# Will this change to a Trainium2 kernel pass its check?

The kernel runs 3 model parts in a row (mamba780, stable3, mt5d) on the 8 cores of one Trainium2 chip. It is written with Tile and Bass and kept as a source tree under src/, which a build step joins into one file. The check builds it, runs it in the instruction-level simulator with the race detector on, and compares the outputs with a reference. The source before the change passes.

## The change

~~~diff
--- a/src/mamba780/outproj.py
+++ b/src/mamba780/outproj.py
@@ -5,7 +5,7 @@
 from src.mamba780.config import CC, D, EPS, INNER, OUT, PARTS, T
 from src.stable3.config import FIRST
 PAIR = 2 * OUT
-WARM = 20
+WARM = 28
 def open_exchange(k):
     return exchange.Exchange(k, k["m_all"][:].bitcast(F32), exchange.SWAP)
 def shares(k, swap):
@@ -22,7 +22,7 @@
     pe.warm(k, 4, k["m_mg"][:].rearrange("p c t -> p (c t)"), WARM)
 def project(k):
     nc, every, total = k.nc, k["m_all"], k["m_rms"][:]
-    nc.vector.tensor_reduce(out=total, in_=every[:].bitcast(F32)[:, :, OUT // 2], axis=AX.X, op=ALU.add)
+    k.stream.hold(nc.vector.tensor_reduce(out=total, in_=every[:].bitcast(F32)[:, :, OUT // 2], axis=AX.X, op=ALU.add))
     inverse_root(k, total, total, 1.0 / INNER, EPS)
     ps = k.bank(0, (T, OUT), F32, "m_ps_out")
     pe.chain(k, ps[:], [(k["ident"][:], every[:, r, :OUT]) for r in range(8)])
--- a/src/mt5d/attention.py
+++ b/src/mt5d/attention.py
@@ -1,38 +1,40 @@
 from src.common import exchange, pe
 from src.common.base import ALU, F32, FN, P, ds
 from src.mt5d.config import CH, D, E, GROUPS, HALF, HEADS, KC, SCALE, T
-WARM = 60
+WARM = 75
 def heads(k, bank, weight, ht, name):
     ps = k.bank(bank, (E, HEADS, T), F32, name)
     for h in range(HEADS):
         pe.chain(k, ps[:, h, :], [(weight[:, c, h * E : (h + 1) * E], ht[:, c, :]) for c in range(KC)])
     return ps
-def soften(k, soft, h, s, p, axis):
-    nc = k.nc
-    top, total, inverse = (soft[:, n, h : h + 1] for n in range(3))
-    nc.vector.tensor_reduce(out=top, in_=s, axis=axis, op=ALU.max)
-    nc.vector.tensor_scalar(out=top, in0=top, scalar1=-SCALE, scalar2=None, op0=ALU.mult)
-    nc.scalar.activation(out=p, in_=s, func=FN.Exp, scale=SCALE, bias=top, accum_out=total)
-    nc.vector.reciprocal(out=inverse, in_=total)
-    nc.vector.tensor_scalar(out=p, in0=p, scalar1=inverse, scalar2=None, op0=ALU.mult)
+def peak(k, soft, part, s, axis):
+    top = soft[:, 0, part]
+    k.nc.vector.tensor_reduce(out=top, in_=s, axis=axis, op=ALU.max)
+    k.nc.vector.tensor_scalar(out=top, in0=top, scalar1=-SCALE, scalar2=None, op0=ALU.mult)
+def rise(k, soft, h, s, p):
+    k.nc.scalar.activation(out=p, in_=s, func=FN.Exp, scale=SCALE, bias=soft[:, 0, h : h + 1], accum_out=soft[:, 1, h : h + 1])
+def level(k, soft, h, p):
+    inverse = soft[:, 2, h : h + 1]
+    k.nc.vector.reciprocal(out=inverse, in_=soft[:, 1, h : h + 1])
+    k.nc.vector.tensor_scalar(out=p, in0=p, scalar1=inverse, scalar2=None, op0=ALU.mult)
 def send(k, ps, every):
     mix = k["t_mix"]
     k.nc.vector.tensor_copy(mix[:].unsqueeze(1), ps[:, ds(k.pid("vector") % 2, 1), :])
     exchange.gather(k, every[:], mix[:])
-    pe.warm(k, 3, mix[:], WARM)
+    pe.warm(k, 6, mix[:], WARM)
 def mixed(k, ps, h, terms):
     rows, n = (slice(E * h, E * h + E), 0) if h < 2 else (slice(0, P), 1)
     pe.chain(k, ps[rows, n, :], terms)
 def columns(h):
     return slice(E * h, E * h + E) if h < 2 else slice(2 * E, 4 * E)
 def project(k, every, weight, x, out):
-    ps = k.bank(0, (T, 2, 512), F32, "t_ps_o")
     for half in range(2):
         part = slice(half * HALF, (half + 1) * HALF)
+        ps = k.bank(half, (T, HALF), F32, "t_ps_o")
         terms = []
         for g in range(GROUPS):
             for s, rows in enumerate((P, CH - P)):
                 terms.append((every[:rows, 2 * g + s, :], weight[:rows, g, s, part]))
-        pe.chain(k, ps[:, half, :HALF], terms)
-    k.nc.vector.tensor_tensor(out=out.rearrange("t (a n) -> t a n", a=2), in0=ps[:, :, :HALF], in1=x.rearrange("t (a n) -> t a n", a=2), op=ALU.add)
+        pe.chain(k, ps[:], terms)
+        k.nc.vector.tensor_tensor(out=out[:, part], in0=ps[:], in1=x[:, part], op=ALU.add)
 
--- a/src/mt5d/cross.py
+++ b/src/mt5d/cross.py
@@ -1,25 +1,31 @@
 from src.common import pe
 from src.common.base import AX, BF16, F32, P
 from src.mt5d import attention, norm
-from src.mt5d.config import E, HEADS, M, MC, T
+from src.mt5d.config import HEADS, M, MC, T
 def run(k):
-    nc = k.nc
-    norm.scaled(k, k["t_x1"][:], "cross")
+    nc, x = k.nc, k["t_x1"][:]
+    norm.scaled(k, x, "cross")
     ht = norm.turned(k, "cross", 1)
     q = attention.heads(k, 6, k["t_wcq"], ht, "t_ps_cq")
     nc.scalar.copy(k["t_q_cross"][:], q[:])
-    mix = k.bank(5, (P, 2, T), F32, "t_ps_cmix")
+    soft, s = k["t_soft_cross"], {}
     for h in range(HEADS):
-        s = k.bank(2 * (h % 2), (T, 2, 512), F32, "t_ps_cs")
+        s[h] = k.bank(2 * h, (T, 2, 512), F32, "t_ps_cs")
         for half in range(2):
-            pe.chain(k, s[:, half, : M // 2], [(k["t_q_cross"][:, h, :], k["t_ck"][:, h, half * M // 2 : (half + 1) * M // 2])])
-        p = k["t_cp"][:, h, :]
-        attention.soften(k, k["t_soft_cross"], h, s[:, :, : M // 2], p.rearrange("t (a r) -> t a r", a=2), AX.XY)
-        pt = k.bank(4, (P, MC, T), BF16, "t_ps_cpt")
+            pe.chain(k, s[h][:, half, : M // 2], [(k["t_q_cross"][:, h, :], k["t_ck"][:, h, half * M // 2 : (half + 1) * M // 2])])
+        attention.peak(k, soft, slice(h, h + 1), s[h][:, :, : M // 2], AX.XY)
+    p = [k["t_cp"][:, h, :] for h in range(HEADS)]
+    for h in range(HEADS):
+        attention.rise(k, soft, h, s[h][:, :, : M // 2], p[h].rearrange("t (a r) -> t a r", a=2))
+    mix = k.bank(0, (P, 2, T), F32, "t_ps_cmix")
+    for h in range(HEADS):
+        attention.level(k, soft, h, p[h])
+        pt = k.bank(6 + h % 2, (P, MC, T), BF16, "t_ps_cpt")
         for n in range(MC):
-            pe.flip(k, pt[:, n, :], p[:, n * P : (n + 1) * P])
-        nc.vector.tensor_copy(k["t_cpt"][:, h], pt[:])
+            pe.flip(k, pt[:, n, :], p[h][:, n * P : (n + 1) * P])
+        copy = nc.vector.tensor_copy if h < 2 else nc.scalar.copy
+        copy(k["t_cpt"][:, h], pt[:])
         attention.mixed(k, mix, h, [(k["t_cv"][:, c, attention.columns(h)], k["t_cpt"][:, h, c, :]) for c in range(MC)])
     attention.send(k, mix, k["t_all_cross"])
-    attention.project(k, k["t_all_cross"], k["t_wco"], k["t_x1"][:], k["t_x2"][:])
+    attention.project(k, k["t_all_cross"], k["t_wco"], x, k["t_x2"][:])
 
--- a/src/mt5d/ffn.py
+++ b/src/mt5d/ffn.py
@@ -18,12 +18,10 @@
     every = k["t_hall"]
     exchange.gather(k, every[:], k["t_hid"][:])
     pe.warm(k, 4, k["t_hid"][:], WARM)
-    ps = k.bank(0, (T, 2, 512), F32, "t_ps_down")
     for half in range(2):
         part = slice(half * HALF, (half + 1) * HALF)
-        terms = [(every[:, r, j * T : (j + 1) * T], k[f"t_wd{r // 4}"][:, FC * (r % 4) + j, part]) for r in range(8) for j in range(FC)]
-        pe.chain(k, ps[:, half, :HALF], terms)
-    out = k["t_out"][:].rearrange("t (a n) -> t a n", a=2)
-    nc.vector.tensor_tensor(out=out, in0=ps[:, :, :HALF], in1=k["t_x2"][:].rearrange("t (a n) -> t a n", a=2), op=ALU.add)
-    nc.sync.dma_start(out=k.outs[2][:, :], in_=k["t_out"][:])
+        ps = k.bank(half, (T, HALF), F32, "t_ps_down")
+        pe.chain(k, ps[:], [(every[:, r, j * T : (j + 1) * T], k[f"t_wd{r // 4}"][:, FC * (r % 4) + j, part]) for r in range(8) for j in range(FC)])
+        nc.vector.tensor_tensor(out=k["t_out"][:, part], in0=ps[:], in1=k["t_x2"][:, part], op=ALU.add)
+        nc.sync.dma_start(out=k.outs[2][:, part], in_=k["t_out"][:, part])
 
--- a/src/mt5d/plan.py
+++ b/src/mt5d/plan.py
@@ -1,21 +1,21 @@
 from src.common.base import BF16, F32, P, at
 from src.mt5d.config import CH, D, E, FC, FF, GROUPS, HEADS, KC, M, MC, T
 ROWS = [
-    ("t_mem", (P, MC, D), BF16, "stable_out", "mt5_self"),
-    ("t_wck", (P, KC, CH), BF16, "mt5_self", "mt5_self"),
-    ("t_wcv", (P, KC, CH), BF16, "mt5_self", "mt5_self"),
+    ("t_mem", (P, MC, D), BF16, "stable_t2", "stable_out"),
+    ("t_wck", (P, KC, CH), BF16, "stable_t2", "stable_out"),
+    ("t_wcv", (P, KC, CH), BF16, "stable_t2", "stable_out"),
     ("t_g", (P, 3, KC), BF16, "stable_t2", "mt5_self"),
-    ("t_wq", (P, KC, CH), BF16, "stable_out", "mt5_self"),
-    ("t_wk", (P, KC, CH), BF16, "stable_out", "mt5_self"),
-    ("t_wv", (P, KC, CH), BF16, "stable_out", "mt5_self"),
+    ("t_wq", (P, KC, CH), BF16, "stable_t2", "mt5_self"),
+    ("t_wk", (P, KC, CH), BF16, "stable_t2", "mt5_self"),
+    ("t_wv", (P, KC, CH), BF16, "stable_t2", "mt5_self"),
     ("t_wo", (P, GROUPS, 2, D), BF16, "mt5_self", "mt5_self"),
     ("t_wcq", (P, KC, CH), BF16, "mt5_self", "mt5_cross"),
     ("t_wco", (P, GROUPS, 2, D), BF16, "mt5_cross", "mt5_cross"),
     ("t_wg", (P, KC, FF), BF16, "mt5_cross", "mt5_ffn"),
     ("t_wu", (P, KC, FF), BF16, "mt5_cross", "mt5_ffn"),
     *((f"t_wd{n}", (P, 4 * FC, D), BF16, ("mt5_cross", "mt5_ffn")[n], "mt5_ffn") for n in range(2)),
-    ("t_memT", (P, KC, MC, P), BF16, "mt5_self", "mt5_self"),
-    ("t_ck", (E, HEADS, M), BF16, "mt5_self", "mt5_cross"),
+    ("t_memT", (P, KC, MC, P), BF16, "stable_t2", "stable_out"),
+    ("t_ck", (E, HEADS, M), BF16, "stable_t2", "mt5_cross"),
     ("t_cv", (P, MC, 4 * E), BF16, "stable_t2", "mt5_cross"),
     ("t_gain", (P, 3, KC), F32, "stable_t2", "mt5_ffn"),
     ("t_mix", (P, T), BF16, "stable_t2", "mt5_cross"),
@@ -44,10 +44,8 @@
     def one(source):
         return [(at[:], source)]
     yield "t_g", [(at[:, n], i[f"g_{name}"][:].rearrange("(p c) -> p c", p=P)) for n, name in enumerate("acm")]
-    for n in ("q", "k", "v"):
-        yield f"t_w{n}", one(by_feature(f"w_{n}"))
     yield "t_mem", one(i["mem"][:, :].rearrange("(p c) n -> p c n", p=P))
-    for n in ("ck", "cv"):
+    for n in ("ck", "cv", "q", "k", "v"):
         yield f"t_w{n}", one(by_feature(f"w_{n}"))
     for n in ("o", "cq", "co"):
         if n[-1] == "o":
--- a/src/mt5d/selfattn.py
+++ b/src/mt5d/selfattn.py
@@ -1,13 +1,11 @@
 from src.common import pe
 from src.common.base import ALU, AX, BF16, F32, P, spread
-from src.mt5d import attention, memory, norm
-from src.mt5d.config import CH, D, E, HEADS, KC, MC, T
+from src.mt5d import attention, norm
+from src.mt5d.config import CH, D, HEADS, KC, T
 def run(k):
     nc = k.nc
     x = k["s_every"][:].rearrange("t r n -> t (r n)")[:, :D]
     norm.scaled(k, x, "self")
-    for n in range(MC):
-        memory.transpose(k, n)
     ht = norm.turned(k, "self", 0)
     q = attention.heads(k, 0, k["t_wq"], ht, "t_ps_q")
     nc.scalar.copy(k["t_q_self"][:], q[:])
@@ -16,24 +14,23 @@
     s = k.bank(3, (T, HEADS, T), F32, "t_ps_s")
     for h in range(HEADS):
         pe.chain(k, s[:, h, :], [(k["t_q_self"][:, h, :], k["t_k"][:, h, :])])
-    nc.vector.tensor_tensor(out=k["t_s"][:], in0=s[:], in1=spread(k["causal"][:], 1, HEADS), op=ALU.add)
     v = k.bank(2, (T, CH), F32, "t_ps_v")
     pe.chain(k, v[:], [(ht[:, c, :], k["t_wv"][:, c, :]) for c in range(KC)])
     nc.scalar.copy(k["t_v"][:, :CH], v[:])
+    soft = k["t_soft_self"]
+    nc.vector.tensor_tensor(out=k["t_s"][:], in0=s[:], in1=spread(k["causal"][:], 1, HEADS), op=ALU.add)
+    attention.peak(k, soft, slice(0, HEADS), k["t_s"][:], AX.X)
     for h in range(HEADS):
-        attention.soften(k, k["t_soft_self"], h, k["t_s"][:, h, :], k["t_p"][:, h, :], AX.X)
+        attention.rise(k, soft, h, k["t_s"][:, h, :], k["t_p"][:, h, :])
+    nc.vector.reciprocal(out=soft[:, 2], in_=soft[:, 1])
+    nc.vector.tensor_tensor(out=k["t_p"][:], in0=k["t_p"][:], in1=spread(soft[:, 2], 2, T), op=ALU.mult)
     pt = k.bank(4, (T, HEADS, T), BF16, "t_ps_pt")
     mix = k.bank(5, (P, 2, T), F32, "t_ps_mix")
-    memory.keys(k, 0)
     for h in range(HEADS):
         pe.flip(k, pt[:, h, :], k["t_p"][:, h, :])
     nc.vector.tensor_copy(k["t_pt"][:], pt[:])
     for h in range(HEADS):
         attention.mixed(k, mix, h, [(k["t_v"][:, attention.columns(h)], k["t_pt"][:, h, :])])
     attention.send(k, mix, k["t_all_self"])
-    for h in range(1, HEADS):
-        memory.keys(k, h)
-    for n in range(MC):
-        memory.values(k, n)
     attention.project(k, k["t_all_self"], k["t_wo"], x, k["t_x1"][:])
 
--- a/src/schedule.py
+++ b/src/schedule.py
@@ -4,7 +4,9 @@
 from src.mamba780 import mix as mamba_mix
 from src.mamba780 import norm as mamba_norm
 from src.mamba780 import outproj as mamba_out
+from src.mt5d import config as mt5_config
 from src.mt5d import cross, ffn, memory, selfattn
+from src.mt5d.config import MC
 from src.stable3 import norm as stable_norm
 from src.stable3 import outproj as stable_out
 from src.stable3 import qkv, scores, values
@@ -47,48 +49,68 @@
     mamba_out.project(k)
     k.enter("mamba_hand")
     mamba_out.hand_over(k, k["s_y0"])
+def attention(k):
+    half = {}
+    def fold(t, a):
+        half[t, a] = scores.fold(k, a)
+    scores.multiply(k, 0, 0)
+    qkv.project(k, 1)
+    fold(0, 0)
+    scores.multiply(k, 0, 1)
+    qkv.project(k, 2)
+    fold(0, 1)
+    scores.sums(k, 0, 0, half[0, 0])
+    k.enter("stable_t1")
+    scores.multiply(k, 1, 0)
+    new = qkv.pairs(k, 1, 2)
+    scores.sums(k, 0, 1, half[0, 1])
+    qkv.new_scores(k, new)
+    scores.softmax(k, 0)
+    mix = k.bank(7, (P, HEADS * B), F32, "s_ps_mix")
+    for t in range(TILES):
+        if t == 1:
+            k.enter("stable_t2")
+        more = t + 1 < TILES
+        if more:
+            fold(t + 1, 0)
+            scores.multiply(k, t + 1, 1)
+            fold(t + 1, 1)
+            scores.sums(k, t + 1, 0, half[t + 1, 0])
+        values.weights(k, t)
+        values.turn(k, t)
+        if t + 2 < TILES:
+            scores.multiply(k, t + 2, 0)
+        values.mix(k, t, mix)
+        if t == 0:
+            mamba_out.store(k, k["s_y0"])
+        if more:
+            scores.sums(k, t + 1, 1, half[t + 1, 1])
+            scores.softmax(k, t + 1)
+    return mix
 def stable(k):
     stable_norm.vectors(k)
     stable_norm.norm(k)
     k.enter("stable_norm")
-    stable_norm.plain_row(k)
     k.enter("stable_qkv")
     k.enter("stable_pairs")
     qkv.query(k)
+    stable_norm.plain_row(k)
     values.clear_pad(k)
     k.enter("stable_t0")
-    tile = {}
-    def products(t, a):
-        if t < TILES:
-            if a == 0 and t > 0:
-                k.enter(f"stable_t{t}")
-            tile[t, a] = scores.products(k, t, a)
-    def sums(t, a):
-        if t < TILES:
-            scores.sums(k, t, a, tile[t, a])
-    new = qkv.key_and_value(k)
-    products(0, 0)
-    products(0, 1)
-    qkv.new_scores(k, new)
-    sums(0, 0)
-    mix = k.bank(7, (P, HEADS * B), F32, "s_ps_mix")
-    for t in range(TILES):
-        products(t + 1, 0)
-        sums(t, 1)
-        scores.softmax(k, t)
-        values.weights(k, t)
-        products(t + 1, 1)
-        values.turn(k, t)
-        sums(t + 1, 0)
-        values.mix(k, t, mix)
-        if t == 0:
-            mamba_out.store(k, k["s_y0"])
+    mix = attention(k)
     values.finish(k, mix)
     stable_out.send(k)
     memory.prepare(k)
+    for n in range(MC):
+        memory.transpose(k, n)
+    memory.keys(k, 0)
     k.enter("stable_out")
     stable_out.project(k)
     stable_out.hand_over(k)
+    for h in range(1, mt5_config.HEADS):
+        memory.keys(k, h)
+    for n in range(MC):
+        memory.values(k, n)
     stable_out.store(k)
 def mt5(k):
     k.enter("mt5_self")
--- a/src/stable3/norm.py
+++ b/src/stable3/norm.py
@@ -19,7 +19,7 @@
     nc, stat, mean = k.nc, k["s_stat"], k["s_mean"]
     sent = k["s_y0"][:].bitcast(F32)[:, :, OUT // 2 :].rearrange("p r (n s) -> p r n s", n=2)
     parts = stat[:, :16].rearrange("p (r n) s -> p r n s", n=2)
-    nc.vector.tensor_copy(parts, sent)
+    k.stream.hold(nc.vector.tensor_copy(parts, sent))
     nc.vector.tensor_copy(stat[:, 16:], stat[:, :11])
     nc.vector.bn_aggr(out=mean[:, :2], in_=stat[:])
     inverse_root(k, mean[:, 2:3], mean[:, 1:2], 1.0, EPS)
--- a/src/stable3/plan.py
+++ b/src/stable3/plan.py
@@ -1,28 +1,28 @@
 from src.common.base import BF16, F32, P, at
 from src.mamba780.config import SLOT
 from src.stable3.config import B, BLOCK, CH, D, E, FILLED, GROUP, HALF, HEADS, KC, S, TILES, TURN, WIDE
-SHORT, LONG = 256, 2560
+LONG = 2560
 ROWS = [
     ("s_y0", (B, 8, SLOT), BF16, "mamba_hand", "stable_t1"),
     ("s_x2", (B, D), BF16, "stable_norm", "stable_out"),
     ("s_g", (2 * KC, P), BF16, "boot", "stable_norm"),
     ("s_turn", (1, 2 * TURN), BF16, "boot", "stable_norm"),
     ("s_wq", (P, KC, CH), BF16, "boot", "stable_pairs"),
-    ("s_wk", (P, KC, CH), BF16, "mamba_mix", "stable_t0"),
-    ("s_wv", (P, KC, CH), BF16, "mamba_mix", "stable_t0"),
-    *((f"s_k{t}{a}", (P, HALF, E), BF16, "boot" if t == 0 else "mamba_hand", f"stable_t{t}") for t in range(TILES) for a in range(2)),
-    *((f"s_v{t}{a}", (P, FILLED), BF16, "mamba_hand" if t < 2 else "stable_t1", f"stable_t{t}") for t in range(TILES) for a in range(2)),
+    ("s_wk", (P, KC, CH), BF16, "mamba_hand", "stable_t1"),
+    ("s_wv", (P, KC, CH), BF16, "stable_norm", "stable_t1"),
+    *((f"s_k{t}{a}", (P, HALF, E), BF16, "boot" if t == 0 else "stable_norm", f"stable_t{t}") for t in range(TILES) for a in range(2)),
+    *((f"s_v{t}{a}", (P, FILLED), BF16, "stable_norm" if t < 2 else "stable_t1", f"stable_t{t}") for t in range(TILES) for a in range(2)),
     ("s_wo", (E, 32, CH), BF16, "stable_t1", "stable_out"),
     ("s_gb", (P, 2, KC), F32, "mamba_norm", "stable_norm"),
-    ("s_cs", (P, 2, 2 * TURN), F32, "mamba_norm", "stable_t0"),
+    ("s_cs", (P, 2, 2 * TURN), F32, "mamba_norm", "stable_t1"),
     ("s_stat", (B, 27, 6), F32, "mamba_hand", "stable_norm"),
     ("s_mean", (B, 4), F32, "mamba_hand", "stable_norm"),
     ("s_xn", (B, WIDE), BF16, "mamba_hand", "stable_norm"),
-    ("s_ht", (P, KC, B), BF16, "mamba_hand", "stable_t0"),
-    ("s_qkv", (B, 3, CH), BF16, "stable_pairs", "stable_t0"),
-    ("s_rot", (P, 2, TILES, 2 * TURN), F32, "stable_pairs", "stable_t0"),
+    ("s_ht", (P, KC, B), BF16, "mamba_hand", "stable_t1"),
+    ("s_qkv", (B, 3, CH), BF16, "stable_pairs", "stable_t1"),
+    ("s_rot", (P, 2, TILES, 2 * TURN), F32, "stable_pairs", "stable_t1"),
     ("s_q", (P, TILES, E), BF16, "stable_pairs", "stable_t2"),
-    ("s_kn", (P, TILES, E), F32, "stable_t0", "stable_t0"),
+    ("s_kn", (P, TILES, E), F32, "stable_t0", "stable_t1"),
     ("s_vn", (P, TILES, E), F32, "stable_t0", "stable_t2"),
     ("s_new", (P, TILES), F32, "stable_t0", "stable_t2"),
     *((f"s_prod{a}", (P, HALF, E), BF16, "stable_pairs", "stable_t2") for a in range(2)),
@@ -39,10 +39,8 @@
 def loads(k):
     i = k.ins
     past = i["stable3_k_past"].rearrange("b h s e -> (b h) s e").rearrange("(t p) s e -> t p s e", p=P)
-    keys = [(f"s_k{t}{a}", [(at[:], past[t, :, a * HALF : (a + 1) * HALF, :])], SHORT if t == 0 else LONG) for t in range(TILES) for a in range(2)]
-    halves = [slice(n * CH // 2, (n + 1) * CH // 2) for n in range(2)]
-    weight = {n: i[f"stable3_w_{n}"].rearrange("(c p) n -> p c n", p=P) for n in "qkv"}
-    new = [(f"s_w{n}", [(at[:, :, half], weight[n][:, :, half]) for half in halves]) for n in "qkv"]
+    keys = [(f"s_k{t}{a}", [(at[:], past[t, :, a * HALF : (a + 1) * HALF, :])], LONG) for t in range(TILES) for a in range(2)]
+    new = [(f"s_w{n}", [(at[:], i[f"stable3_w_{n}"].rearrange("(c p) n -> p c n", p=P))]) for n in "qkv"]
     past = i["stable3_v_past"].rearrange("b h (p i) e -> (b h p) (i e)", i=GROUP).rearrange("(o p) n -> p o n", p=P)
     values = [(f"s_v{n // 2}{n % 2}", [(at[:], past[:, n * BLOCK : (n + 1) * BLOCK, :])]) for n in range(2 * TILES)]
     yield new[0]
--- a/src/stable3/qkv.py
+++ b/src/stable3/qkv.py
@@ -24,10 +24,6 @@
 def query(k):
     project(k, 0)
     rotate(k, pairs(k, 0, 1)[:, :, 0], k["s_q"])
-def key_and_value(k):
-    project(k, 1)
-    project(k, 2)
-    return pairs(k, 1, 2)
 def new_scores(k, row):
     nc = k.nc
     rotate(k, row[:, :, 0], k["s_kn"])
--- a/src/stable3/scores.py
+++ b/src/stable3/scores.py
@@ -1,12 +1,12 @@
 from src.common import pe
 from src.common.base import ALU, AX, F32, FN, P, spread
 from src.stable3.config import E, GROUP, HALF, RUN, SCALE
-def products(k, t, a):
-    prod, part = k[f"s_prod{a}"], HALF // 2
-    k.nc.vector.tensor_tensor(out=prod[:], in0=k[f"s_k{t}{a}"][:], in1=spread(k["s_q"][:, t, :], 1, HALF), op=ALU.mult)
-    ps = k.bank(2 * a, (P, 2, 512), F32, "s_ps_s")
+def multiply(k, t, a):
+    k.nc.vector.tensor_tensor(out=k[f"s_prod{a}"][:], in0=k[f"s_k{t}{a}"][:], in1=spread(k["s_q"][:, t, :], 1, HALF), op=ALU.mult)
+def fold(k, a):
+    ps, part = k.bank(2 * a, (P, 2, 512), F32, "s_ps_s"), HALF // 2
     for g in range(2):
-        rows = prod[:, g * part : (g + 1) * part]
+        rows = k[f"s_prod{a}"][:, g * part : (g + 1) * part]
         out = ps[:, g, : part * RUN].rearrange("p (s e) -> p s e", e=RUN)
         pe.chain(k, out, [(k["ident"][:], rows[:, :, e : e + RUN]) for e in range(0, E, RUN)])
     return ps
~~~

## Review

The change moves tile life spans, bank numbers and the order of the steps in the stable and mt5 parts. Which files make up src/, so that the placement, stream and bank code can be located?

~~~text
$ wc -l src/*
    1 src/NAME
  206 src/build.py
   49 src/common/arena.py
   22 src/common/base.py
   29 src/common/consts.py
   16 src/common/exchange.py
   16 src/common/kernel.py
    7 src/common/norms.py
   11 src/common/order.py
   12 src/common/pe.py
   25 src/common/stream.py
   26 src/main.py
   24 src/mamba780/config.py
    9 src/mamba780/conv.py
   26 src/mamba780/decay.py
   27 src/mamba780/inproj.py
   28 src/mamba780/mix.py
   37 src/mamba780/norm.py
   41 src/mamba780/outproj.py
   67 src/mamba780/plan.py
   37 src/mt5d/attention.py
   17 src/mt5d/config.py
   24 src/mt5d/cross.py
   28 src/mt5d/ffn.py
   25 src/mt5d/memory.py
   16 src/mt5d/norm.py
   62 src/mt5d/plan.py
   38 src/mt5d/selfattn.py
  106 src/schedule.py
   25 src/stable3/config.py
   47 src/stable3/norm.py
   15 src/stable3/outproj.py
   59 src/stable3/plan.py
   36 src/stable3/qkv.py
   29 src/stable3/scores.py
   29 src/stable3/values.py
 1272 total
~~~

The listing shows 1272 lines, with arena.py, stream.py, order.py, kernel.py, exchange.py and pe.py in src/common holding the shared machinery. What does arena.py say about placement?

~~~text
$ grep -rnE . src/common/arena.py
1:from src.common.base import P, WORD
2:SBUF_BYTES = 212_800
3:ALIGN = 64
4:BANK = 2048
5:BANKS = 8
6:def width(shape, dtype):
7:    n = WORD[dtype]
8:    for s in shape[1:]:
9:        n *= s
10:    return n
11:class Arena:
12:    def __init__(self, tc, stages, rows):
13:        self.tc, self.order = tc, {s: i for i, s in enumerate(stages)}
14:        self.rows = {r[0]: r for r in rows}
15:        assert len(self.rows) == len(rows), "a tile name is used twice"
16:        self.offset = self._place(rows)
17:        self.tiles, self.counts = {}, {}
18:    def _life(self, row):
19:        a, b = self.order[row[3]], self.order[row[4]]
20:        assert a <= b, row
21:        return a, b
22:    def _place(self, rows):
23:        offset, placed = {}, []
24:        for row in sorted(rows, key=lambda r: (-width(r[1], r[2]), self._life(r)[0])):
25:            size = -(-width(row[1], row[2]) // ALIGN) * ALIGN
26:            a, b = self._life(row)
27:            taken = sorted((o, o + s) for o, s, c, d in placed if a <= d and c <= b)
28:            at = 0
29:            for lo, hi in taken:
30:                if at + size <= lo:
31:                    break
32:                at = max(at, hi)
33:            assert at + size <= SBUF_BYTES, f"no room for {row[0]}: {at + size} bytes"
34:            offset[row[0]] = at
35:            placed.append((at, size, a, b))
36:        self.used = max(o + s for o, s, _, _ in placed)
37:        return offset
38:    def open(self, stack):
39:        self.sbuf = stack.enter_context(self.tc.sbuf_pool(name="arena", bufs=1))
40:        self.psum = stack.enter_context(self.tc.psum_pool(name="banks", bufs=1))
(49 lines in all)
~~~

Arena places tiles greedily by width and stage life, asserts 212800 bytes per partition, and opens one SBUF pool and one PSUM pool with bufs=1. What does stream.py hold about stages, holds and loads?

~~~text
$ grep -rnE . src/common/stream.py
1:from src.common.order import follow
2:RING = 14
3:LOADED = 16
4:class Stream:
5:    def __init__(self, k, lists):
6:        self.k, self.waiting = k, [load for loads in lists for load in loads]
7:        self.ring = [k.tc.alloc_semaphore(f"load_{n}") for n in range(RING)]
8:        self.turn, self.held = 0, None
9:    def hold(self, arrived):
10:        self.held = arrived
11:    def start(self, name, pieces, longest=None, queue="sync"):
12:        k, sem = self.k, self.ring[self.turn % RING]
13:        self.turn += 1
14:        tile = k[name]
15:        with k.tc.tile_critical(name=f"load_{name}", done={(sem, LOADED * len(pieces)): [tile[:]]}) as section:
16:            for index, source in pieces:
17:                getattr(k.nc, queue).dma_start(out=tile[index], in_=source, max_dma_last_dim=longest).then_inc(sem, LOADED)
18:        if self.held is not None:
19:            follow(k, section, self.held.ins, "bulk load after a gather")
20:    def reach(self, stage):
21:        order, rows = self.k.arena.order, self.k.arena.rows
22:        now = [load for load in self.waiting if order[rows[load[0]][3]] <= order[stage]]
23:        self.waiting = [load for load in self.waiting if order[rows[load[0]][3]] > order[stage]]
24:        for load in now:
25:            self.start(*load)
~~~

stream.start takes the next of 14 semaphores in turn, opens a tile_critical with a done count of 16 per piece, and orders the load after the held instruction, if one is set. Which tiles of stable3/plan.py do the remaining rows and loads give?

~~~text
$ cat -n src/stable3/plan.py | sed -n '1,59p'
1	from src.common.base import BF16, F32, P, at
2	from src.mamba780.config import SLOT
3	from src.stable3.config import B, BLOCK, CH, D, E, FILLED, GROUP, HALF, HEADS, KC, S, TILES, TURN, WIDE
4	SHORT, LONG = 256, 2560
5	ROWS = [
6	    ("s_y0", (B, 8, SLOT), BF16, "mamba_hand", "stable_t1"),
7	    ("s_x2", (B, D), BF16, "stable_norm", "stable_out"),
8	    ("s_g", (2 * KC, P), BF16, "boot", "stable_norm"),
9	    ("s_turn", (1, 2 * TURN), BF16, "boot", "stable_norm"),
10	    ("s_wq", (P, KC, CH), BF16, "boot", "stable_pairs"),
11	    ("s_wk", (P, KC, CH), BF16, "mamba_mix", "stable_t0"),
12	    ("s_wv", (P, KC, CH), BF16, "mamba_mix", "stable_t0"),
13	    *((f"s_k{t}{a}", (P, HALF, E), BF16, "boot" if t == 0 else "mamba_hand", f"stable_t{t}") for t in range(TILES) for a in range(2)),
14	    *((f"s_v{t}{a}", (P, FILLED), BF16, "mamba_hand" if t < 2 else "stable_t1", f"stable_t{t}") for t in range(TILES) for a in range(2)),
15	    ("s_wo", (E, 32, CH), BF16, "stable_t1", "stable_out"),
16	    ("s_gb", (P, 2, KC), F32, "mamba_norm", "stable_norm"),
17	    ("s_cs", (P, 2, 2 * TURN), F32, "mamba_norm", "stable_t0"),
18	    ("s_stat", (B, 27, 6), F32, "mamba_hand", "stable_norm"),
19	    ("s_mean", (B, 4), F32, "mamba_hand", "stable_norm"),
20	    ("s_xn", (B, WIDE), BF16, "mamba_hand", "stable_norm"),
21	    ("s_ht", (P, KC, B), BF16, "mamba_hand", "stable_t0"),
22	    ("s_qkv", (B, 3, CH), BF16, "stable_pairs", "stable_t0"),
23	    ("s_rot", (P, 2, TILES, 2 * TURN), F32, "stable_pairs", "stable_t0"),
24	    ("s_q", (P, TILES, E), BF16, "stable_pairs", "stable_t2"),
25	    ("s_kn", (P, TILES, E), F32, "stable_t0", "stable_t0"),
26	    ("s_vn", (P, TILES, E), F32, "stable_t0", "stable_t2"),
27	    ("s_new", (P, TILES), F32, "stable_t0", "stable_t2"),
28	    *((f"s_prod{a}", (P, HALF, E), BF16, "stable_pairs", "stable_t2") for a in range(2)),
29	    ("s_s", (P, TILES, S), F32, "stable_t0", "stable_t2"),
30	    ("s_soft", (P, TILES, 8), F32, "stable_t0", "stable_t2"),
31	    ("s_p", (P, TILES, S), BF16, "stable_t0", "stable_t2"),
32	    *((f"s_{n}{a}", (P, GROUP, P), BF16, "stable_t0", "stable_t2") for n in ("pm", "pt") for a in range(2)),
33	    ("s_vs", (P, TILES, P), BF16, "stable_t0", "stable_t2"),
34	    ("s_mix", (E, HEADS, B), BF16, "stable_t2", "stable_out"),
35	    ("s_all", (E, 8, HEADS * B), BF16, "stable_t1", "stable_out"),
36	    ("s_out", (B, CH), BF16, "stable_out", "stable_out"),
37	    ("s_every", (B, 8, CH), BF16, "stable_out", "mt5_self"),
38	]
39	def loads(k):
40	    i = k.ins
41	    past = i["stable3_k_past"].rearrange("b h s e -> (b h) s e").rearrange("(t p) s e -> t p s e", p=P)
42	    keys = [(f"s_k{t}{a}", [(at[:], past[t, :, a * HALF : (a + 1) * HALF, :])], SHORT if t == 0 else LONG) for t in range(TILES) for a in range(2)]
43	    halves = [slice(n * CH // 2, (n + 1) * CH // 2) for n in range(2)]
44	    weight = {n: i[f"stable3_w_{n}"].rearrange("(c p) n -> p c n", p=P) for n in "qkv"}
45	    new = [(f"s_w{n}", [(at[:, :, half], weight[n][:, :, half]) for half in halves]) for n in "qkv"]
46	    past = i["stable3_v_past"].rearrange("b h (p i) e -> (b h p) (i e)", i=GROUP).rearrange("(o p) n -> p o n", p=P)
47	    values = [(f"s_v{n // 2}{n % 2}", [(at[:], past[:, n * BLOCK : (n + 1) * BLOCK, :])]) for n in range(2 * TILES)]
48	    yield new[0]
49	    yield from keys[:2]
50	    yield from new[1:]
51	    yield from keys[2:4]
52	    yield from values[:2]
53	    yield from keys[4:]
54	    yield from values[2:]
55	    yield "s_wo", [(at[:], i["stable3_w_o"][:, :].rearrange("(h e) n -> e h n", e=E))]
56	def small_loads(k):
57	    i = k.ins
58	    yield "s_g", [(at[n * KC : (n + 1) * KC], i[f"stable3_{name}_a"][:].rearrange("(c p) -> c p", p=P)) for n, name in enumerate("gb")]
59	    yield "s_turn", [(at[:, :TURN], i["stable3_cos"][:, :]), (at[:, TURN:], i["stable3_sin"][:, :])]
~~~

The rows show s_v0x live to stable_t0. Which lines of values.py touch s_v tiles, banks and the mix bank, now that stage entries and bank reuse moved?

~~~text
$ grep -rnE . src/stable3/values.py
1:from src.common import pe
2:from src.common.base import ALU, BF16, F32, P, spread
3:from src.stable3.config import BLOCK, E, FILLED, GROUP, HEADS, S
4:def weights(k, t):
5:    nc, soft = k.nc, k["s_soft"][:, t]
6:    inverse, p = soft[:, 4:5], k["s_p"][:, t, :]
7:    nc.vector.tensor_scalar(out=p, in0=p, scalar1=inverse, scalar2=None, op0=ALU.mult)
8:    out = k[f"s_pm{t % 2}"][:].rearrange("m i (g p) -> m i g p", g=GROUP)
9:    mask = spread(k["octet"][:], 1, GROUP)
10:    nc.vector.tensor_tensor(out=out, in0=spread(p.rearrange("m (i p) -> m i p", i=GROUP), 2, GROUP), in1=mask, op=ALU.mult)
11:    nc.vector.tensor_scalar(out=k["s_vs"][:, t, :E], in0=k["s_vn"][:, t, :], scalar1=soft[:, 3:4], scalar2=inverse, op0=ALU.mult, op1=ALU.mult)
12:def turn(k, t):
13:    ps = k.bank(4 + t % 2, (P, GROUP, P), BF16, "s_ps_pt")
14:    for i in range(GROUP):
15:        pe.flip(k, ps[:, i, :], k[f"s_pm{t % 2}"][:, i, :])
16:    k.nc.scalar.copy(k[f"s_pt{t % 2}"][:], ps[:])
17:def mix(k, t, ps):
18:    pe.chain(k, ps[:, t * P : (t + 1) * P], [(k["s_vs"][:, t, :], k["ident"][:])], first=t == 0, last=False)
19:    pt = k[f"s_pt{t % 2}"]
20:    for o in range(2 * BLOCK):
21:        v, first, at = k[f"s_v{t}{o // BLOCK}"], o * GROUP, o % BLOCK * GROUP * E
22:        for i in range(GROUP):
23:            a = at + i * E
24:            w = min(P, FILLED - a)
25:            pe.chain(k, ps[:w, t * P + first : t * P + first + GROUP], [(v[:, a : a + w], pt[:, i, first : first + GROUP])], first=False)
26:def clear_pad(k):
27:    k.nc.gpsimd.memset(k["s_vs"][:, :, E:], 0.0)
28:def finish(k, ps):
29:    k.nc.vector.tensor_copy(k["s_mix"][:], ps[:E].rearrange("e (b h) -> e h b", h=HEADS))
~~~

values.py line 21 reads s_v{t} in mix, and new attention() enters stable_t1 before mix(0) and stable_t2 before mix(1), so s_v0x and s_v1x are read after their life. What do the docs say about a tile placed on another tile's bytes and about release?

~~~text
$ grep -rnE '[Rr]eleas|overlap|offset=|deadlock' docs
(library or docs, not printed)
~~~

The search pointed to docs/trainium-docs/programming-models/02-tile.md lines 48 to 54, which says that tiles with offsets may overlap and that a first write waits. What does it state about an access to an older tile after a newer one on the same bytes?

~~~text
$ cat -n docs/trainium-docs/programming-models/02-tile.md | sed -n '25,104p'
(library or docs, not printed)
~~~

02-tile.md line 48 states, for tiles placed with offset=, that Tile delays the first write of a tile until earlier-written tiles sharing its bytes have been used for the last time, so the late reads of s_v0x and s_v1x are likely waited for. How do exchange.py lines guard remote writes into such bytes?

~~~text
$ grep -rnE . src/common/exchange.py
1:from src.common.base import CORES
2:GROUP = [list(range(CORES))]
3:ARRIVALS = 16
4:class Exchange:
5:    def __init__(self, k, every, how=dict(repeat="R p f -> S p R f")):
6:        self.every, self.how = every, how
7:        self.block = k.tc.collective(replica_groups=GROUP, shared_outs=[every], sems=1)
8:        self.handle = self.block.__enter__()
9:    def send(self, mine):
10:        cc = self.handle
11:        cc.remote_dma_broadcast_einops(self.every, mine, remote_sem=cc.sems[0], **self.how)
12:        cc.wait_inc(cc.sems[0], ARRIVALS, acquire=[self.every])
13:        self.block.__exit__(None, None, None)
14:SWAP = dict(rearrange="R p S f -> S p R f")
15:def gather(k, every, mine):
16:    Exchange(k, every).send(mine)
~~~

Each exchange lists shared_outs (exchange.py line 7). Which lines in all of src/ gather, take a bank, set a hold, or define the follow order?

~~~text
$ grep -rnE 'hold\(|follow|"pick"|dma_start|def (warm|chain|flip|spread|gather)|add_manual_dep|SWAP|\.gather\(|bank\(|pe\.warm' src
src/stable3/norm.py:8:    g = k.bank(6, (P, 2 * KC), BF16, "s_ps_g")
src/stable3/norm.py:11:    ps = k.bank(6, (P, 2 * TURN), F32, "s_ps_turn")
src/stable3/norm.py:34:        ps = k.bank(bank, (P, b - a, B), BF16, "s_ps_ht")
src/stable3/values.py:13:    ps = k.bank(4 + t % 2, (P, GROUP, P), BF16, "s_ps_pt")
src/stable3/outproj.py:5:    exchange.gather(k, k["s_all"][:], k["s_mix"][:].rearrange("e h b -> e (h b)"))
src/stable3/outproj.py:8:    ps = k.bank(0, (B, CH), F32, "s_ps_out")
src/stable3/outproj.py:12:    exchange.gather(k, k["s_every"][:], k["s_out"][:])
src/stable3/outproj.py:15:    k.nc.gpsimd.dma_start(out=k.outs[1][:, :], in_=every[:].rearrange("p r n -> p (r n)"))
src/stable3/scores.py:7:    ps = k.bank(2 * a, (P, 2, 512), F32, "s_ps_s")
src/stable3/qkv.py:5:    ps = k.bank((1, 6, 7)[n], (B, CH), F32, "s_ps_qkv")
src/stable3/qkv.py:9:    ps = k.bank(4, (P, TILES, 512), F32, "s_ps_pair")
src/stable3/qkv.py:12:        pe.chain(k, row[:, t], [(k["pick"][:, t, h, :], k["s_qkv"][:, first : first + count, h * E : (h + 1) * E]) for h in range(HEADS)])
src/mamba780/mix.py:5:    ps = k.bank(7, (P, T), F32, "m_ps_link")
src/mamba780/mix.py:9:    ps = k.bank(3, (P, CC, P), BF16, "m_ps_val")
src/mamba780/mix.py:17:    ps = k.bank(6, (P, CC, T), F32, "m_ps_mix")
src/mamba780/mix.py:26:    ss = k.bank(7, (P, 1), F32, "m_ps_ss")
src/mamba780/norm.py:5:def spread_vectors(k):
src/mamba780/norm.py:6:    ps = k.bank(3, (P, 3 * HEADS), F32, "m_ps_vec")
src/mamba780/norm.py:15:    col = k.bank(7, (P, UC, TAPS), BF16, "m_ps_tap")
src/mamba780/norm.py:23:    col = k.bank(7, (P, CC), BF16, "m_ps_go")
src/mamba780/norm.py:32:        ps = k.bank(4 + half, (P, KC // 2, T), BF16, "m_ps_ht")
src/mamba780/inproj.py:5:    ps = k.bank(6, (P, HEADS), F32, "m_ps_dt")
src/mamba780/inproj.py:11:        self.ps = k.bank(bank, (P, chunks, T), F32, "ps_" + name)
src/mamba780/decay.py:17:    run = k.bank(6, (P, HEADS), F32, "m_ps_run")
src/mamba780/decay.py:20:    ps = k.bank(4, (P, HEADS, T), F32, "m_ps_fade")
src/mamba780/conv.py:5:    ps = k.bank(0, (P, UC, T), F32, "m_ps_conv")
src/mamba780/outproj.py:10:    return exchange.Exchange(k, k["m_all"][:].bitcast(F32), exchange.SWAP)
src/mamba780/outproj.py:15:        ps = k.bank(n, (T, PAIR), F32, "m_ps_share")
src/mamba780/outproj.py:22:    pe.warm(k, 4, k["m_mg"][:].rearrange("p c t -> p (c t)"), WARM)
src/mamba780/outproj.py:27:    ps = k.bank(0, (T, OUT), F32, "m_ps_out")
src/mamba780/outproj.py:35:    exchange.gather(k, every[:].bitcast(F32), k["m_out"][FIRST:].bitcast(F32))
src/mamba780/outproj.py:36:    pe.warm(k, 4, k["m_out"][:, :OUT], 2 * WARM)
src/mamba780/outproj.py:39:    k.nc.gpsimd.dma_start(out=out[FIRST:], in_=every[:, :, :OUT])
src/mamba780/outproj.py:40:    exchange.gather(k, first[:], k["m_out"][:FIRST, :OUT])
src/mamba780/outproj.py:41:    k.nc.gpsimd.dma_start(out=out[:FIRST], in_=first[:])
src/schedule.py:18:    pe.warm(k, 7, k["ones"][:], 20)
src/schedule.py:74:    mix = k.bank(7, (P, HEADS * B), F32, "s_ps_mix")
src/common/base.py:18:def spread(ap, axis, n):
src/common/arena.py:46:    def bank(self, first, shape, dtype, name):
src/common/stream.py:1:from src.common.order import follow
(76 lines in all)
~~~

stable3/outproj.py line 5 gathers s_all; 36 of the 76 lines were cut from the listing. When a later section reuses one of the ring semaphores, does 02-tile.md order its increments after the earlier waits, or leave that to the kernel?

~~~text
$ cat -n docs/trainium-docs/programming-models/02-tile.md | sed -n '135,166p'
(library or docs, not printed)
~~~

02-tile.md line 157 says, for sections with done=, that Tile holds back an increment of a listed semaphore while the earlier section's count is unfinished; by line 153, code after such a section that needs what the body did with a listed tile waits for the value listed for that tile. Which lines of src/ call stream.hold, define follow, or issue a DMA on the sync queue?

~~~text
$ grep -rnE '\.hold\(|def follow|add_manual_dep|nc\.sync|return .*ap|def spread|k\.held' src
src/mamba780/norm.py:5:def spread_vectors(k):
src/common/base.py:18:def spread(ap, axis, n):
src/common/base.py:22:    return out.broadcast_to(shape)
src/common/arena.py:49:        return self.psum.tile(list(shape), dtype, name=f"{name}_{n}", offset=first * BANK)
src/common/order.py:2:def follow(k, later, earlier, reason):
src/common/order.py:4:    k.tc.add_manual_dep(later, earlier.name, info, reason=reason)
src/common/order.py:7:    k.tc.add_manual_dep(later.ins, earlier.ins.name, info, reason=reason)
src/common/norms.py:7:    return inverse_root(k, out, out, 1.0 / x.shape[-1], eps)
src/mt5d/ffn.py:28:    nc.sync.dma_start(out=k.outs[2][:, :], in_=k["t_out"][:])
~~~

The grep over src/ finds no existing stream.hold caller, so the change is the first to run stream.py line 19 with a section and an instruction; order.py defines follow at line 2 and calls add_manual_dep at line 4. What does lib yield from tile_critical, and does add_manual_dep accept it?

~~~text
$ grep -rnE 'def tile_critical|def add_manual_dep|yield (critical|section|inst|.*crit)|class .*Critical|-> .*[Cc]ritical|add_manual_dep\(.*(crit|section)' lib/concourse
(library or docs, not printed)
~~~

tile_rust.pyi line 298 yields BassTileCriticalSection, an Instruction per mybir.pyi line 1315, so stream.py line 19 likely passes a fitting object; lines 2 to 7 of order.py were not seen whole. Not read: order.py as a whole, the body of norm.turned and stable3/outproj.py as a whole. Does the check accept the late reads, the two holds and the reordered bank reuse?

## Verdict

1. The change moves loads to later or earlier stages, splits products into multiply and fold, moves the memory work into stable(), changes banks and adds two holds.
2. Late reads: s_v0x and s_v1x are read by mix one stage late. arena.py's first fit shares bytes by stage life (line 27), and s_all lives from stable_t1. For tiles placed with offset=, 02-tile.md line 48 has Tile delay a tile's first write until earlier-written tiles sharing its bytes have been used for the last time. The s_all gather (stable3/outproj.py line 5) comes after those reads and lists shared_outs (exchange.py line 7), so no cycle appears.
3. Ring of 14 semaphores: for sections with done=, 02-tile.md line 157 has Tile hold back an increment of a listed semaphore while the earlier section's count is unfinished.
4. Banks: each fold follows the sums of the tile before it on its bank; new's row (banks 4 to 6) is read before turn(0); the cross mix on bank 0 follows rise(0).
5. Weightiest risk: hold had no caller before. stream.py line 19 gives follow a section, which tile_rust.pyi line 298 and mybir.pyi line 1315 show to be an Instruction. Each held instruction precedes the loads that are ordered after it. The dependency class in order.py was not seen, so this stays open but likely harmless.

Forecast: passes.

## The check

~~~text
tile_stack_mamba780_stable3_mt5d.py: 34 modules, 1118 lines
Relative error of output 0 in the simulator: 4.145e-03
Relative error of output 1 in the simulator: 5.260e-03
Relative error of output 2 in the simulator: 8.103e-03
1 passed
~~~

## What the pass rests on

The run passed with relative errors 4.145e-03, 5.260e-03 and 8.103e-03. The split of products into multiply and fold leaves s_prod0 with one buffer. Which lines of the changed src/schedule.py order multiply(t + 2, 0) against fold(t + 1, 0)?

~~~text
$ grep -rnE 'multiply|fold|more|TILES|enter\("stable_t' src/schedule.py
13:from src.stable3.config import B, HEADS, TILES
54:    def fold(t, a):
55:        half[t, a] = scores.fold(k, a)
56:    scores.multiply(k, 0, 0)
58:    fold(0, 0)
59:    scores.multiply(k, 0, 1)
61:    fold(0, 1)
63:    k.enter("stable_t1")
64:    scores.multiply(k, 1, 0)
70:    for t in range(TILES):
72:            k.enter("stable_t2")
73:        more = t + 1 < TILES
74:        if more:
75:            fold(t + 1, 0)
76:            scores.multiply(k, t + 1, 1)
77:            fold(t + 1, 1)
81:        if t + 2 < TILES:
82:            scores.multiply(k, t + 2, 0)
86:        if more:
99:    k.enter("stable_t0")
~~~

Which lines of the changed src/ name s_prod, so that writers and readers of the one buffer per half are complete?

~~~text
$ grep -rnE s_prod src
src/stable3/plan.py:28:    *((f"s_prod{a}", (P, HALF, E), BF16, "stable_pairs", "stable_t2") for a in range(2)),
src/stable3/scores.py:5:    k.nc.vector.tensor_tensor(out=k[f"s_prod{a}"][:], in0=k[f"s_k{t}{a}"][:], in1=spread(k["s_q"][:, t, :], 1, HALF), op=ALU.mult)
src/stable3/scores.py:9:        rows = k[f"s_prod{a}"][:, g * part : (g + 1) * part]
~~~

Line 75 folds tile t + 1 before lines 81 and 82 multiply tile t + 2 into s_prod0, and the grep over src/ shows one writer, scores.py line 5, and one reader, line 9. Does putting lines 81 and 82 ahead of line 73 make the check fail, and on which outputs?

Each half has one product tile, s_prod0 or s_prod1, which scores.py line 5 writes and line 9 reads. The change splits these two steps, so the kernel rests on fold(t + 1, 0) at schedule.py line 75 standing before multiply(t + 2, 0) at line 82. With the multiply placed first, Tile sees ordinary ordered accesses to one tile, so neither a deadlock nor a race should appear. fold(1, 0) should then sum the products of tile 2, and half of the scores of tile 1 should be wrong.

~~~diff
--- a/src/schedule.py
+++ b/src/schedule.py
@@ -70,6 +70,8 @@
     for t in range(TILES):
         if t == 1:
             k.enter("stable_t2")
+        if t + 2 < TILES:
+            scores.multiply(k, t + 2, 0)
         more = t + 1 < TILES
         if more:
             fold(t + 1, 0)
@@ -78,8 +80,6 @@
             scores.sums(k, t + 1, 0, half[t + 1, 0])
         values.weights(k, t)
         values.turn(k, t)
-        if t + 2 < TILES:
-            scores.multiply(k, t + 2, 0)
         values.mix(k, t, mix)
         if t == 0:
             mamba_out.store(k, k["s_y0"])
~~~

Likely wrong values: the build and the run should finish, output 0 should keep 4.145e-03, output 1 should exceed its tolerance, and output 2 likely does too, since mt5 reads s_every.

~~~text
tile_stack_mamba780_stable3_mt5d.py: 34 modules, 1118 lines
Relative error of output 0 in the simulator: 4.145e-03
Relative error of output 1 in the simulator: 2.006e-01
Relative error of output 2 in the simulator: 2.400e-01
E   AssertionError: relative error 2.006278e-01 > 2e-2 in output 1
E   assert 0.200627849663491 < 0.02
1 failed
~~~

## Why

In src/stable3/scores.py, multiply writes s_prod0 or s_prod1 at line 5 and fold reads it at line 9; each half has one such tile. In the changed src/schedule.py, fold(t + 1, 0) at line 75 stands ahead of multiply(t + 2, 0) at line 82, so s_prod0 still holds the products of tile t + 1 when folded. With that multiply moved ahead of the fold, the build and the run finished, output 0 stayed at 4.145e-03, and outputs 1 and 2 rose to 2.006e-01 and 2.400e-01. The runs do not isolate the tile placement, the two holds, the ring semaphores or the banks. In the source before the change and in the version that passed, each fold of s_prod0 came before the next multiply into it; in the version that failed, one multiply came first.

Read before the verdict: src/stable3/plan.py:1-59, docs/trainium-docs/programming-models/02-tile.md:25-104, docs/trainium-docs/programming-models/02-tile.md:135-166.
